# Will this change to a Trainium2 kernel pass its check?

The kernel runs 3 model parts in a row (unet, mamba780, pythia1b) on the 8 cores of one Trainium2 chip. It is written with Tile and Bass and kept as a source tree under src/, which a build step joins into one file. The check builds it, runs it in the instruction-level simulator with the race detector on, and compares the outputs with a reference. The source before the change passes.

## The change

~~~diff
--- a/src/common/vectors.py
+++ b/src/common/vectors.py
@@ -10,13 +10,13 @@
     ("dtc", "const", 4576, (96, 5), F32),
     ("vm", "const", 4608, (128, 19), F32),
     ("vp", "const", 4704, (128, 80), F32),
-    ("vrow_t", "w_pythia", 36864, (4, 512), BF),
-    ("vrow_p", "w_pythia", 38144, (80, 128), BF),
-    ("vrow_g", "w_pythia", 38400, (3, 128), BF),
-    ("vrow_h", "w_pythia", 38656, (6, 128), BF),
-    ("dtsrc", "w_pythia", 38912, (3, 6), BF),
-    ("dtrow", "w_pythia", 38944, (3, 96), BF),
-    ("headsel", "w_pythia", 39168, (6, 3, 128), F32),
+    ("vrow_t", "w_pythia", 65536, (4, 512), BF),
+    ("vrow_p", "w_pythia", 66560, (80, 128), BF),
+    ("vrow_g", "w_pythia", 66816, (3, 128), BF),
+    ("vrow_h", "w_pythia", 67072, (6, 128), BF),
+    ("dtsrc", "w_pythia", 67328, (3, 6), BF),
+    ("dtrow", "w_pythia", 67360, (3, 96), BF),
+    ("headsel", "w_pythia", 67584, (6, 3, 128), F32),
 ]
 UNET = ("g_r1", "b_r1", "b_c1c", "time", "g_r2", "b_r2", "b_c2c", "g_at", "b_at", "b_o")
 HEAD = dict(bq_own=0, bk_own=1, bv_own=2, bq_sh=3, bk_sh=4, bv_sh=5)
--- a/src/loads.py
+++ b/src/loads.py
@@ -36,15 +36,15 @@
                + [(s.wdb, s.wdb[:, 0:10, 96:128], rows(low[0:1280], 10)), (s.wdb, s.wdb[:, 10:12, 96:128], rows(low[1280:1536], 2))])
 def scores(k):
     s, i = k.s, k.i
-    return 10, repeated(s.wz, i["mamba780_w_z"][:, :], [(0, 5), (5, 10)])
+    return 8, (repeated(s.wz, i["mamba780_w_z"][:, :], [(0, 5), (5, 10)]) + by_chunk(s.pk, i["pythia1b_w_k"][:, :], 2) + by_chunk(s.pv, i["pythia1b_w_v"][:, :], 2))
 def keys(k):
-    return 13, cache(k.s.kn, k.i["pythia1b_k_past"])
+    return 15, cache(k.s.kn, k.i["pythia1b_k_past"])
+def proj(k):
+    return 2, by_chunk(k.s.po, k.i["pythia1b_w_o"][:, :], 2)
 def project(k):
-    return 7, by_chunk(k.s.wmo, k.i["mamba780_w_o"][:, :], 3) + by_chunk(k.s.pup, k.i["pythia1b_w_up"][:, :], 8)
+    return 4, by_chunk(k.s.wmo, k.i["mamba780_w_o"][:, :], 3) + by_chunk(k.s.pup, k.i["pythia1b_w_up"][:, :], 8)
 def tail(k):
-    return 2, by_chunk(k.s.pk, k.i["pythia1b_w_k"][:, :], 2)
-def tail_out(k):
-    return 4, by_chunk(k.s.pv, k.i["pythia1b_w_v"][:, :], 2)
+    return 15, cache(k.s.val, k.i["pythia1b_v_past"])
 def norm(k):
-    return 6, cache(k.s.val, k.i["pythia1b_v_past"]) + by_chunk(k.s.po, k.i["pythia1b_w_o"][:, :], 2) + by_chunk(k.s.pdown, k.i["pythia1b_w_down"][:, :], 8)
+    return 2, by_chunk(k.s.pdown, k.i["pythia1b_w_down"][:, :], 8)
 
--- a/src/mamba/output.py
+++ b/src/mamba/output.py
@@ -1,14 +1,13 @@
-from src.common import exchange, stream
+from src.common import exchange
 from src.common.types import OP, X
 from src.mamba.config import EPS, OUT, TAIL
 INNER = 3072
-def tail(k, loads):
+def tail(k):
     nc, s = k.nc, k.s
     with exchange.opened(k, [s.mg24all[:], s.ss24all[:]], 2) as cc:
         exchange.gather(k, cc, [(s.mg24all[:], s.mg24[:].rearrange("p n t -> p (n t)"), "R p f -> S p R f", None), (s.ss24all[:], s.ss24[:], "R p f -> S (R p) f", None)])
     done = {(k.pe, 2): [s.mg24all[:], s.ss24all[:], s.onesf[:], s.wmo[:]], (k.dve, 2): [s.y1t[:], s.r24[:], s.xres24[:], *k.whole(6, 7)], (k.pool, 1): [s.r24[:], s.mhalf[:]]}
     with k.tc.tile_critical(name="mamba_tail_out", done=done):
-        stream.issue(k, done, loads, [(k.pe, 1)])
         for c in range(24):
             m = nc.tensor.matmul(k.bank(6, TAIL, OUT), lhsT=s.mg24all[:, c // 3, TAIL * (c % 3) : TAIL * (c % 3) + TAIL], rhs=s.wmo[:, c, :], start=c == 0, stop=c == 23)
         m.then_inc(k.pe, 1)
@@ -19,29 +18,27 @@
         nc.gpsimd.tensor_tensor(s.r24[:, 1:2], s.r24[:, 0:1], s.mhalf[0:TAIL], OP.pow).then_inc(k.pool, 1)
         nc.vector.wait_ge(k.pool, 1)
         nc.vector.scalar_tensor_tensor(s.y1t[:], k.bank(6, TAIL, OUT), s.r24[:, 1:2], s.xres24[:], OP.mult, OP.add).then_inc(k.dve, 1)
-def everything(k):
+def scales(k):
     nc, s = k.nc, k.s
-    v = nc.vector
-    rows = [k.y1d[128 * tt : 128 * tt + 128, :] for tt in range(3)]
+    done = {(k.pool, 1): [s.r2[:], s.mhalf[:]], (k.dve, 2): [s.ssall[:], s.r2[:]]}
+    with k.tc.tile_critical(name="mamba_scales", done=done):
+        nc.vector.reduce_sum(s.r2[:, 0:3], s.ssall[:].rearrange("p r f -> p (r f)").rearrange("p (q t) -> p t q", t=3), axis=X).then_inc(k.dve, 1)
+        nc.vector.wait_ge(k.dve, 1)
+        nc.vector.tensor_scalar(s.r2[:, 0:3], s.r2[:, 0:3], 1.0 / INNER, EPS, OP.mult, OP.add).then_inc(k.dve, 1)
+        nc.gpsimd.wait_ge(k.dve, 2)
+        nc.gpsimd.tensor_tensor(s.r2[:, 3:6], s.r2[:, 0:3], s.mhalf[:].broadcast_to([128, 3]), OP.pow).then_inc(k.pool, 1)
+def block(k, tt):
+    nc, s = k.nc, k.s
+    rows, y = k.y1d[128 * tt : 128 * tt + 128, :], getattr(s, f"y1_{tt}")
     x = [s.mgall0, s.mgall1, s.mgall2]
-    with exchange.opened(k, rows, 3) as cc:
-        done = {(k.pe, 3): [*(m[:] for m in x), s.wmo[:]], (k.pool, 1): [s.r2[:], s.mhalf[:]], (k.dve, 5): [s.ssall[:], s.r2[:], s.xres[:], *k.whole(0, 2, 4)]}
-        for tt in range(3):
-            done[(k.dve, 3 + tt)] = done.get((k.dve, 3 + tt), []) + [getattr(s, f"y1_{tt}")[:]]
-        with k.tc.tile_critical(name="mamba_out", done=done):
-            v.reduce_sum(s.r2[:, 0:3], s.ssall[:].rearrange("p r f -> p (r f)").rearrange("p (q t) -> p t q", t=3), axis=X).then_inc(k.dve, 1)
-            v.wait_ge(k.dve, 1)
-            v.tensor_scalar(s.r2[:, 0:3], s.r2[:, 0:3], 1.0 / INNER, EPS, OP.mult, OP.add).then_inc(k.dve, 1)
-            nc.gpsimd.wait_ge(k.dve, 2)
-            nc.gpsimd.tensor_tensor(s.r2[:, 3:6], s.r2[:, 0:3], s.mhalf[:].broadcast_to([128, 3]), OP.pow).then_inc(k.pool, 1)
-            v.wait_ge(k.pool, 1)
-            for tt in range(3):
-                for c in range(24):
-                    m = nc.tensor.matmul(k.bank(2 * tt, 128, OUT), lhsT=x[c % 3][:, c // 3, 128 * tt : 128 * tt + 128], rhs=s.wmo[:, c, :], start=c == 0, stop=c == 23)
-                m.then_inc(k.pe, 1)
-                v.wait_ge(k.pe, tt + 1)
-                v.scalar_tensor_tensor(getattr(s, f"y1_{tt}")[:], k.bank(2 * tt, 128, OUT), s.r2[:, 3 + tt : 4 + tt], s.xres[:, tt, :], OP.mult, OP.add).then_inc(k.dve, 1)
-        exchange.gather(k, cc, [(rows[tt], getattr(s, f"y1_{tt}")[:], "R p c -> S p (R c)", None) for tt in range(3)])
-    for tt in range(3):
-        nc.sync.dma_start(out=k.o[1][128 * tt : 128 * tt + 128, :], in_=rows[tt])
+    with exchange.opened(k, [rows], 1) as cc:
+        done = {(k.pe, 1): [*(m[:] for m in x), s.wmo[:]], (k.dve, 1): [y[:], s.r2[:], s.xres[:], *k.whole(2 * (tt % 2))]}
+        with k.tc.tile_critical(name=f"mamba_out{tt}", done=done):
+            for c in range(24):
+                m = nc.tensor.matmul(k.bank(2 * (tt % 2), 128, OUT), lhsT=x[c % 3][:, c // 3, 128 * tt : 128 * tt + 128], rhs=s.wmo[:, c, :], start=c == 0, stop=c == 23)
+            m.then_inc(k.pe, 1)
+            nc.vector.wait_ge(k.pe, 1)
+            nc.vector.scalar_tensor_tensor(y[:], k.bank(2 * (tt % 2), 128, OUT), s.r2[:, 3 + tt : 4 + tt], s.xres[:, tt, :], OP.mult, OP.add).then_inc(k.dve, 1)
+        exchange.gather(k, cc, [(rows, y[:], "R p c -> S p (R c)", None)])
+    nc.sync.dma_start(out=k.o[1][128 * tt : 128 * tt + 128, :], in_=rows)
 
--- a/src/pythia/intake.py
+++ b/src/pythia/intake.py
@@ -28,7 +28,7 @@
         nc.gpsimd.tensor_tensor(s.lmv[:, 3:4], s.lmv[:, 2:3], s.mhalf[0:B], OP.pow).then_inc(k.pool, 1)
         v.wait_ge(k.pool, 1)
         v.tensor_scalar(s.pn[:], s.yg[:, 0:1536], s.lmv[:, 0:1], s.lmv[:, 3:4], OP.subtract, OP.mult).then_inc(k.dve, 1)
-        busy(k, 16, 6)
+        busy(k, 4, 6)
         nc.tensor.wait_ge(k.dve, 7)
         for c in range(12):
             m = nc.tensor.matmul(k.bank(5, 128, B, B * c), lhsT=s.pn[:, 128 * c : 128 * c + 128], rhs=s.ident[0:B, 0:B], start=True, stop=True)
--- a/src/schedule.py
+++ b/src/schedule.py
@@ -26,7 +26,7 @@
     steps.prepare(k)
     vectors.turn_pythia(k)
     m_in.prepare(k)
-    proj.output(k)
+    proj.output(k, loads.proj(k))
     m_pr.taps(k)
     cache.turn_keys(k, 0, 6, (6, 7))
 def mamba(k):
@@ -35,19 +35,22 @@
     m_in.local_moves(k)
     m_tail.tail(k, loads.tail(k))
     gates.gate(k, 0)
-    m_out.tail(k, loads.tail_out(k))
+    m_out.tail(k)
     p_in.receive(k)
-    cache.turn_keys(k, 6, 12, (6, 7))
     gates.gate(k, 1)
+def pythia(k):
+    p_in.norm(k, loads.norm(k))
     gates.gate(k, 2)
     gates.grams(k)
-def pythia(k):
-    p_in.norm(k, loads.norm(k))
-    k.nc.sync.dma_start(out=k.o[0][:, :], in_=k.y0d[:, 0:1280])
+    cache.turn_keys(k, 6, 12, (6, 7))
     ssd.mix(k)
     heads.heads(k)
     p_in.residual(k)
-    m_out.everything(k)
     p_out.down(k)
+    m_out.scales(k)
+    m_out.block(k, 0)
     p_out.finish(k)
+    m_out.block(k, 1)
+    m_out.block(k, 2)
+    k.nc.sync.dma_start(out=k.o[0][:, :], in_=k.y0d[:, 0:1280])
 
--- a/src/unet/attention.py
+++ b/src/unet/attention.py
@@ -51,9 +51,9 @@
         for tt in range(NT[h]):
             m = t.matmul(k.bank(BANKP[h], 64, 128, 128 * tt), lhsT=hd.tok[h][:, tt, :], rhs=s.ident[:], start=True, stop=True)
         m.then_inc(k.pe, 1)
-    values(0), values(1), first("s", 0, 0), first("s", 1, 0), first(0, 0, 1), turn("s"), first(0, 1, 2)
-    second("s", 0, 2), second("s", 1, 2), second("s", 2, 2), first(0, 2, 3), first(0, 3, 4), second("s", 3, 3), values(2)
-    first(1, 0, 5), first(1, 1, 6), turn(0), values(3)
+    values(0), values(1), busy(k, 8, 5), first("s", 0, 0), first("s", 1, 0), busy(k, 2, 5), first(0, 0, 1), busy(k, 2, 5)
+    turn("s"), first(0, 1, 2), busy(k, 2, 5), second("s", 0, 2), second("s", 1, 2), second("s", 2, 2), first(0, 2, 3), busy(k, 2, 6)
+    first(0, 3, 4), second("s", 3, 3), values(2), first(1, 0, 5), busy(k, 2, 6), first(1, 1, 6), busy(k, 1, 6), turn(0), values(3)
     second(0, 0, 7), second(0, 1, 7), second(0, 2, 7), mix("s"), first(1, 2, 7), second(0, 3, 9), first(1, 3, 8), back("s")
     mix(0), busy(k, 3, 6), turn(1), second(1, 0, 14), second(1, 1, 14), second(1, 2, 14), back(0), second(1, 3, 15), busy(k, 2, 6), mix(1), busy(k, 3, 6), back(1), busy(k, 6, 6)
 def scalar_engine(k, hd):
--- a/src/unet/proj.py
+++ b/src/unet/proj.py
@@ -1,9 +1,9 @@
-from src.common import exchange
+from src.common import exchange, stream
 from src.common.types import OP
 from src.common.vectors import UNET
 from src.common.warm import busy
 from src.unet.config import T
-def output(k):
+def output(k, loads):
     nc, s = k.nc, k.s
     t, v, a = nc.tensor, nc.vector, nc.scalar
     steps = [(s.wos[:, i, :], s.mixs_all[:].rearrange("p r f -> p (r f)")[:, i * T : i * T + T]) for i in range(4)]
@@ -13,6 +13,7 @@
         done = {(k.pe, 2): [s.wos[:], s.wo0[:], s.wo1[:], s.mixs_all[:], s.mix0_all[:], s.mix1_all[:]], (k.pe, 5): [s.qsel[:], s.pb[:], s.ident[:], s.ones[:], *k.whole(6)],
                 (k.dve, 1): [s.y0a[:]], (k.dve, 2): [s.y0b[:], s.x1a[:], s.x1b[:], s.uvec[:], *k.whole(0, 2)], (k.act, 3): [s.y0tok[:], s.pb[:], *k.whole(2, 4, 5)]}
         with k.tc.tile_critical(name="unet_proj", done=done):
+            stream.issue(k, done, loads, [(k.pe, 1)])
             for lo, hi in ((0, 4), (4, 12), (12, 20)):
                 if lo == 12:
                     busy(k, 12, 6)
~~~

## Review

The change moves seven vector tiles of zone w_pythia to offset 65536 and up, regroups the loads, splits mamba_out and reorders the schedule. Which files make up src/, so that the placement and schedule code can be opened?

~~~text
$ wc -l src/*
    1 src/NAME
  206 src/build.py
   33 src/common/arena.py
   74 src/common/consts.py
   25 src/common/exchange.py
   41 src/common/groupnorm.py
   29 src/common/kit.py
   28 src/common/stream.py
    2 src/common/tables.py
    8 src/common/types.py
   77 src/common/vectors.py
    6 src/common/warm.py
   49 src/loads.py
   27 src/main.py
   11 src/mamba/config.py
   22 src/mamba/gates.py
   51 src/mamba/intake.py
   46 src/mamba/output.py
   56 src/mamba/plan.py
  101 src/mamba/project.py
   77 src/mamba/ssd.py
   27 src/mamba/steps.py
   65 src/mamba/tail.py
   19 src/pythia/cache.py
    8 src/pythia/config.py
   97 src/pythia/heads.py
   53 src/pythia/intake.py
   35 src/pythia/output.py
   42 src/pythia/plan.py
   52 src/schedule.py
  105 src/unet/attention.py
    5 src/unet/config.py
   75 src/unet/conv.py
   42 src/unet/intake.py
   45 src/unet/plan.py
   53 src/unet/proj.py
   35 src/unet/qkv.py
 1728 total
~~~

The file listing gave src/schedule.py as 52 lines, and the change reorders steps in it. In which order do the steps stand before the change?

~~~text
$ cat -n src/schedule.py | sed -n '1,52p'
1	from src import loads
2	from src.common import consts, stream, vectors
3	from src.mamba import gates, intake as m_in, output as m_out, project as m_pr, ssd, steps, tail as m_tail
4	from src.pythia import cache, heads, intake as p_in, output as p_out
5	from src.unet import attention as u_at, conv, intake as u_in, proj, qkv as u_qkv
6	def run(k):
7	    with k.tc.manual_schedule():
8	        unet(k)
9	        mamba(k)
10	        pythia(k)
11	def unet(k):
12	    stream.start(k, loads.start(k), vectors.residues(k), loads.first(k))
13	    consts.first(k)
14	    consts.second(k)
15	    k.read_index()
16	    stream.vectors(k, "unet_biases", vectors.heads(k), loads.second(k))
17	    u_in.intake(k)
18	    conv.first(k, loads.conv0(k), consts.third)
19	    stream.vectors(k, "mamba_vectors", vectors.mamba(k))
20	    vectors.turn_heads(k)
21	    conv.second(k, loads.conv1(k))
22	    stream.vectors(k, "pythia_vectors", vectors.pythia(k))
23	    u_qkv.project(k, loads.qkv(k))
24	    u_at.attend(k, loads.scores(k), loads.keys(k))
25	    vectors.turn_mamba(k)
26	    steps.prepare(k)
27	    vectors.turn_pythia(k)
28	    m_in.prepare(k)
29	    proj.output(k)
30	    m_pr.taps(k)
31	    cache.turn_keys(k, 0, 6, (6, 7))
32	def mamba(k):
33	    proj.send_rows(k)
34	    m_pr.project(k, loads.project(k))
35	    m_in.local_moves(k)
36	    m_tail.tail(k, loads.tail(k))
37	    gates.gate(k, 0)
38	    m_out.tail(k, loads.tail_out(k))
39	    p_in.receive(k)
40	    cache.turn_keys(k, 6, 12, (6, 7))
41	    gates.gate(k, 1)
42	    gates.gate(k, 2)
43	    gates.grams(k)
44	def pythia(k):
45	    p_in.norm(k, loads.norm(k))
46	    k.nc.sync.dma_start(out=k.o[0][:, :], in_=k.y0d[:, 0:1280])
47	    ssd.mix(k)
48	    heads.heads(k)
49	    p_in.residual(k)
50	    m_out.everything(k)
51	    p_out.down(k)
52	    p_out.finish(k)
~~~

The file listing gave src/common/vectors.py as 77 lines, and the change moves seven of its tiles. Which code reads the moved vector tiles?

~~~text
$ cat -n src/common/vectors.py | sed -n '1,77p'
1	from src.common.types import BF, F32
2	TENSORS = [
3	    ("vrow_u", "const", 3712, (10, 160), BF),
4	    ("uvec", "const", 4032, (128, 10, 2), F32),
5	    ("vu", "const", 4384, (128, 6), F32),
6	    ("hsel", "const", 4416, (128, 2), F32),
7	    ("gam", "const", 4448, (128, 12), BF),
8	    ("gamf", "const", 4480, (128, 12), F32),
9	    ("skipv", "const", 4544, (128, 3), F32),
10	    ("dtc", "const", 4576, (96, 5), F32),
11	    ("vm", "const", 4608, (128, 19), F32),
12	    ("vp", "const", 4704, (128, 80), F32),
13	    ("vrow_t", "w_pythia", 36864, (4, 512), BF),
14	    ("vrow_p", "w_pythia", 38144, (80, 128), BF),
15	    ("vrow_g", "w_pythia", 38400, (3, 128), BF),
16	    ("vrow_h", "w_pythia", 38656, (6, 128), BF),
17	    ("dtsrc", "w_pythia", 38912, (3, 6), BF),
18	    ("dtrow", "w_pythia", 38944, (3, 96), BF),
19	    ("headsel", "w_pythia", 39168, (6, 3, 128), F32),
20	]
21	UNET = ("g_r1", "b_r1", "b_c1c", "time", "g_r2", "b_r2", "b_c2c", "g_at", "b_at", "b_o")
22	HEAD = dict(bq_own=0, bk_own=1, bv_own=2, bq_sh=3, bk_sh=4, bv_sh=5)
23	G_O = 16
24	COLS = dict(g_a=(0, 16), b_a=(16, 16), g_m=(32, 16), b_m=(48, 16), b_q=(64, 2), b_k=(66, 2), b_v=(68, 2), b_up=(70, 8), cos=(78, 1), sin=(79, 1))
25	def head(s, name):
26	    return s.vu[:, HEAD[name] : HEAD[name] + 1]
27	def residues(k):
28	    srcs = [k.i["unet_" + name] for name in UNET]
29	    return [(0, k.s.vrow_u, [(k.s.vrow_u[n : n + 1, :], src[:, :] if len(src.shape) == 2 else src[:].unsqueeze(0)) for n, src in enumerate(srcs)])]
30	def turn_residues(k):
31	    s = k.s
32	    for n in range(2):
33	        for q in range(4):
34	            m = k.nc.tensor.matmul(k.bank(6, 128, 10, 16 * n)[32 * q : 32 * q + 32], lhsT=s.vrow_u[:, 4 if n else q : 160 : 5], rhs=s.ident[0:10, 0:10], start=True, stop=True)
35	    return m
36	def heads(k):
37	    s = k.s
38	    srcs = [k.i["unet_b_" + n][:] for n in "qkv"]
39	    return [(1, s.hsel, [(s.hsel[:], k.halves[k.own_row(), :].broadcast_to([128, 2]))]),
40	            (2, s.vrow_h, [(s.vrow_h[n : n + 1, :], k.own(src, 128).unsqueeze(0)) for n, src in enumerate(srcs)]
41	             + [(s.vrow_h[n + 3 : n + 4, 0:64], k.shared(src).unsqueeze(0)) for n, src in enumerate(srcs)])]
42	def turn_heads(k):
43	    k.nc.tensor.matmul(k.bank(6, 128, 6), lhsT=k.s.vrow_h[:], rhs=k.s.ident[0:6, 0:6], start=True, stop=True)
44	    k.nc.vector.tensor_copy(k.s.vu[:], k.bank(6, 128, 6))
45	def mamba(k):
46	    s, i = k.s, k.i
47	    taps, g = i["mamba780_taps"][:, :], i["mamba780_g_a"]
48	    return [(3, s.vrow_t, [(s.vrow_t[:, 0:384], k.own(taps, 384)), (s.vrow_t[:, 480:512], taps[:, k.low()])]),
49	            (4, s.vrow_g, [(s.vrow_g[:], i["mamba780_g_o"][:].rearrange("(r c) -> r c", c=128))]),
50	            (5, s.dtsrc, [(s.dtsrc[n : n + 1, :], i["mamba780_" + name][:].unsqueeze(0)) for n, name in enumerate(("dt_bias", "a_log", "skip"))]),
51	            (6, s.gam, [(s.gam[:, 0:10], g[0:1280].rearrange("(p c) -> p c", c=10)), (s.gam[:, 10:12], g[1280:1536].rearrange("(p c) -> p c", c=2))])]
52	def turn_mamba(k):
53	    nc, s = k.nc, k.s
54	    t = nc.tensor
55	    for n in range(4):
56	        t.matmul(k.bank(6, 128, 4, 4 * n), lhsT=s.vrow_t[:, 128 * n : 128 * n + 128], rhs=s.ident[0:4, 0:4], start=True, stop=True)
57	    t.matmul(k.bank(6, 128, 3, G_O), lhsT=s.vrow_g[:], rhs=s.ident[0:3, 0:3], start=True, stop=True)
58	    nc.vector.tensor_copy(s.vm[:], k.bank(6, 128, 19))
59	    nc.vector.tensor_copy(s.gamf[:], s.gam[:])
60	    nc.vector.tensor_copy(s.dtrow[:].rearrange("r (a b) -> r a b", a=3)[:, :, 0:6], s.dtsrc[:].unsqueeze(1).broadcast_to([3, 3, 6]))
61	    t.matmul(k.bank(6, 96, 3, 32), lhsT=s.dtrow[:], rhs=s.ident[0:3, 0:3], start=True, stop=True)
62	    nc.vector.tensor_copy(s.dtc[:, 0:3], k.bank(6, 96, 3, 32))
63	    for a in range(3):
64	        t.matmul(k.bank(6, 128, 1, 40 + a), lhsT=s.headsel[:, a, :], rhs=s.dtc[0:6, 2:3], start=True, stop=True)
65	    nc.vector.tensor_copy(s.skipv[:], k.bank(6, 128, 3, 40))
66	def pythia(k):
67	    s, i = k.s, k.i
68	    rows = [(COLS[n], i["pythia1b_" + n]) for n in ("g_a", "b_a", "g_m", "b_m", "b_q", "b_k", "b_v", "b_up")]
69	    return [(7, s.vrow_p, [(s.vrow_p[r : r + n, :], src[:].rearrange("(r c) -> r c", c=128)) for (r, n), src in rows]
70	             + [(s.vrow_p[COLS[n][0] : COLS[n][0] + 1, 0:32], i["pythia1b_" + n][:, :]) for n in ("cos", "sin")])]
71	def turn_pythia(k):
72	    nc, s = k.nc, k.s
73	    c = COLS["cos"][0]
74	    nc.tensor.matmul(k.bank(6, 128, 80), lhsT=s.vrow_p[:], rhs=s.ident[0:80, 0:80], start=True, stop=True)
75	    nc.vector.tensor_copy(s.vp[:], k.bank(6, 128, 80))
76	    nc.vector.tensor_copy(s.vp[32:64, c : c + 2], s.vp[0:32, c : c + 2])
77	    nc.vector.memset(s.vp[64:128, c : c + 1], 1.0)
~~~

The manual schedule orders unet, mamba, pythia in lines 7 to 52, and the moved vector tiles sit in w_pythia. What else does src/pythia/plan.py place there, and does it meet the new offsets 65536 to 69120?

~~~text
$ cat -n src/pythia/plan.py | sed -n '1,42p'
1	from src.common.types import BF, F32
2	TENSORS = [
3	    ("pdown", "w_unet", 0, (128, 8, 2048), BF),
4	    ("pq", "w_pythia", 0, (128, 16, 256), BF),
5	    ("pk", "w_pythia", 8192, (128, 16, 256), BF),
6	    ("pv", "w_pythia", 16384, (128, 16, 256), BF),
7	    ("pup", "w_pythia", 24576, (128, 16, 1024), BF),
8	    ("kn", "w_unet", 18432, (128, 24, 256), BF),
9	    ("po", "w_pythia", 57344, (128, 2, 2048), BF),
10	    ("kt", "w_pythia", 65536, (128, 2, 24, 128), BF),
11	    ("val", "w_mamba", 18432, (128, 24, 256), BF),
12	    ("yg", "const", 5184, (24, 2048), BF),
13	    ("lst", "const", 9280, (24, 4, 6), F32),
14	    ("lmv", "const", 9376, (24, 4), F32),
15	    ("hwa", "w_mamba", 33184, (128, 16, 24), F32),
16	    ("ha", "w_mamba", 34720, (128, 16, 24), BF),
17	    ("hwm", "w_unet", 32768, (128, 16, 24), F32),
18	    ("pn", "act", 36288, (24, 1536), BF),
19	    ("hm", "act", 39360, (128, 16, 24), BF),
20	    ("qkv", "w_mamba", 30720, (128, 6, 24), F32),
21	    ("qb", "w_mamba", 31296, (128, 2, 24), BF),
22	    ("rtmp", "w_mamba", 31392, (128, 2, 24), F32),
23	    ("prod", "w_mamba", 31584, (128, 2, 24), F32),
24	    ("st", "w_mamba", 31776, (128, 24), F32),
25	    ("pex", "w_mamba", 31872, (24, 129), F32),
26	    ("pp", "w_mamba", 32416, (24, 130), BF),
27	    ("sm", "w_mamba", 32704, (24, 4), F32),
28	    ("ptk", "w_mamba", 32736, (128, 24), BF),
29	    ("dg", "w_mamba", 32800, (24, 24), BF),
30	    ("mixf", "w_mamba", 32864, (128, 2, 24), F32),
31	    ("mixk", "w_mamba", 33056, (128, 2, 24), BF),
32	    ("hid", "w_mamba", 33152, (128, 8, 24), BF),
33	    ("up", "w_pythia", 0, (128, 8, 24), F32),
34	    ("part", "w_pythia", 768, (128, 384), F32),
35	    ("parts8", "w_pythia", 2304, (128, 8, 48), F32),
36	    ("fsum", "w_pythia", 3840, (128, 48), F32),
37	    ("xb", "w_pythia", 4064, (24, 256), F32),
38	    ("bsl", "w_pythia", 5088, (24, 2, 256), BF),
39	    ("xsl", "w_pythia", 6112, (24, 256), BF),
40	    ("res", "w_pythia", 6624, (24, 256), BF),
41	    ("out2", "w_pythia", 8192, (24, 2048), BF),
42	]
~~~

kt at 65536 (12288 bytes) shares bytes with the moved vectors; vectors.py lines 39 to 77 show vrow_t, vrow_p, vrow_g, vrow_h, dtsrc, dtrow and headsel read by the turn functions. Which tiles does src/mamba/plan.py place in each zone?

~~~text
$ cat -n src/mamba/plan.py | sed -n '1,56p'
1	from src.common.types import BF, F32
2	TENSORS = [
3	    ("wz", "w_mamba", 0, (128, 12, 384), BF),
4	    ("wmo", "w_mamba", 9216, (128, 24, 192), BF),
5	    ("wu", "w_mamba", 18432, (128, 12, 384), BF),
6	    ("wdt", "w_mamba", 33024, (128, 12, 6), BF),
7	    ("wdb", "w_mamba", 33184, (128, 12, 128), BF),
8	    *[(f"xf{n}", "late", 2560 + 1536 * n, (128, 2, 384), BF) for n in range(5)],
9	    ("mgall0", "late", 0, (128, 8, 384), BF),
10	    ("mgall1", "late", 6144, (128, 8, 384), BF),
11	    ("mgall2", "w_mamba", 0, (128, 8, 384), BF),
12	    ("xg", "act", 0, (128, 12, 384), BF),
13	    ("sel5", "w_unet", 15616, (26, 5, 128), BF),
14	    ("act3", "act", 10752, (128, 3, 384), BF),
15	    ("bcall", "w_unet", 4096, (32, 8, 384), BF),
16	    ("gate", "act", 14592, (128, 3, 384), BF),
17	    ("rbc", "act", 16896, (128, 384), F32),
18	    ("parts", "act", 18432, (96, 384), BF),
19	    ("vdt", "act", 19200, (128, 3, 384), BF),
20	    ("gt", "act", 21504, (128, 768), BF),
21	    *[(f"mloc{n}", "act", 23040 + 768 * n, (128, 384), BF) for n in range(3)],
22	    ("xres", "act", 25344, (128, 3, 192), BF),
23	    *[(f"y1_{n}", "act", 26496 + 384 * n, (128, 192), BF) for n in range(3)],
24	    ("u", "act", 27648, (128, 3, 400), BF),
25	    ("ub", "act", 30048, (128, 400), BF),
26	    ("bcl", "act", 30848, (32, 384), BF),
27	    ("sq", "act", 31648, (128, 4, 384), BF),
28	    ("dtv", "act", 34720, (96, 384), F32),
29	    ("run", "act", 36256, (96, 384), F32),
30	    ("rem", "act", 37792, (96, 384), F32),
31	    ("hi", "act", 39328, (96, 384), BF),
32	    ("rt", "act", 40096, (128, 8), F32),
33	    ("dtt", "act", 40128, (128, 3, 6), F32),
34	    ("pexp", "act", 40224, (96, 6, 24), BF),
35	    ("gate24", "act", 40512, (128, 3, 24), F32),
36	    ("xres24", "late", 10240, (24, 192), BF),
37	    ("ones96", "late", 10624, (96, 384), F32),
38	    ("g24", "act", 27648, (128, 3, 24), BF),
39	    ("ex24", "act", 27808, (128, 3, 6, 24), BF),
40	    ("m24", "act", 28672, (128, 3, 6, 24), BF),
41	    ("w24", "act", 29536, (128, 3, 24), F32),
42	    ("q24", "act", 29824, (128, 3, 24), BF),
43	    ("mg24", "act", 29984, (128, 3, 24), BF),
44	    ("ss24", "act", 30144, (1, 24), F32),
45	    ("mg24all", "act", 30240, (128, 8, 72), BF),
46	    ("ss24all", "act", 31392, (8, 24), F32),
47	    ("y1t", "act", 31488, (24, 192), BF),
48	    ("r24", "act", 31872, (24, 2), F32),
49	    ("dx", "act", 27648, (128, 2, 768), BF),
50	    ("mm", "act", 30720, (128, 2, 768), BF),
51	    ("wtmp", "act", 33792, (128, 384), F32),
52	    ("msq", "act", 35328, (128, 384), BF),
53	    ("ssrow", "act", 36096, (128, 9), F32),
54	    ("ssall", "const", 9504, (128, 8, 9), F32),
55	    ("r2", "act", 36160, (128, 6), F32),
56	]
~~~

From scores to norm, the load functions of the change return the first numbers 8, 15, 2, 4, 15, 2. What does each load list hold in src/loads.py before the change, and which number goes with which?

~~~text
$ cat -n src/loads.py | sed -n '1,49p'
1	def rows(src, c):
2	    return src.rearrange("(p c) n -> p c n", c=c)
3	def taps(w, src):
4	    return [(w, w[:, j], rows(src[j], 10)) for j in (1, 0, 2)]
5	def attention(k, n, own, sh):
6	    src, w = k.i["unet_w_" + n], k.s.wqkv
7	    return [(w, w[:, :, own : own + 128], rows(k.own(src[:, :], 128), 10)), (w, w[:, :, sh : sh + 64], rows(k.shared(src[:, :]), 10))]
8	def repeated(w, src, cuts):
9	    main = rows(src[0:1280], 10)
10	    return [(w, w[:, lo:hi, :], main[:, lo:hi, :]) for lo, hi in cuts] + [(w, w[:, 10:12, :], rows(src[1280:1536], 2))]
11	def by_chunk(w, src, n):
12	    chunks = src.rearrange("(c p) n -> p c n", p=128)
13	    step = chunks.shape[1] // n
14	    return [(w, w[:, step * i : step * i + step, :], chunks[:, step * i : step * i + step, :]) for i in range(n)]
15	def cache(w, src):
16	    by_position = src[:, 0].rearrange("b s e -> s b e")
17	    return [(w, w[:, b : b + 8, :], by_position[:, b : b + 8, :]) for b in (0, 8, 16)]
18	def start(k):
19	    return 0, [(k.s.xt, k.s.xt[:], k.i["unet_x"][:, :].rearrange("(a p) c -> p a c", p=128))]
20	def first(k):
21	    return 1, taps(k.s.wc1, k.i["unet_w_c1"])
22	def second(k):
23	    return 4, attention(k, "q", 0, 256)[0:1] + attention(k, "k", 128, 320)[0:1]
24	def conv0(k):
25	    return 6, taps(k.s.wc2, k.i["unet_w_c2"]) + attention(k, "q", 0, 256)[1:] + attention(k, "k", 128, 320)[1:] + attention(k, "v", 384, 512)[0:1]
26	def conv1(k):
27	    s, out = k.s, k.i["unet_w_o"]
28	    by_head = out[0:1024, :].rearrange("(r h p) n -> h p r n", h=2, p=64)
29	    return 12, (attention(k, "v", 384, 512)[1:] + [(s.wos, s.wos[:], out[1024:1280, :].rearrange("(i p) n -> p i n", p=64)), (s.wo0, s.wo0[:], by_head[0]), (s.wo1, s.wo1[:], by_head[1])]
30	                + by_chunk(k.s.pq, k.i["pythia1b_w_q"][:, :], 2))
31	def qkv(k):
32	    s, i = k.s, k.i
33	    u, half = i["mamba780_w_u"], [(0, 5), (5, 10)]
34	    low = u[:, k.low()]
35	    return 2, (repeated(s.wdt, i["mamba780_w_dt"][:, :], [(0, 10)]) + repeated(s.wu, k.own(u[:, :], 384), half)
36	               + [(s.wdb, s.wdb[:, 0:10, 96:128], rows(low[0:1280], 10)), (s.wdb, s.wdb[:, 10:12, 96:128], rows(low[1280:1536], 2))])
37	def scores(k):
38	    s, i = k.s, k.i
39	    return 10, repeated(s.wz, i["mamba780_w_z"][:, :], [(0, 5), (5, 10)])
40	def keys(k):
41	    return 13, cache(k.s.kn, k.i["pythia1b_k_past"])
42	def project(k):
43	    return 7, by_chunk(k.s.wmo, k.i["mamba780_w_o"][:, :], 3) + by_chunk(k.s.pup, k.i["pythia1b_w_up"][:, :], 8)
44	def tail(k):
45	    return 2, by_chunk(k.s.pk, k.i["pythia1b_w_k"][:, :], 2)
46	def tail_out(k):
47	    return 4, by_chunk(k.s.pv, k.i["pythia1b_w_v"][:, :], 2)
48	def norm(k):
49	    return 6, cache(k.s.val, k.i["pythia1b_v_past"]) + by_chunk(k.s.po, k.i["pythia1b_w_o"][:, :], 2) + by_chunk(k.s.pdown, k.i["pythia1b_w_down"][:, :], 8)
~~~

The kt overlap is a hazard. Which docs pages say what tile_critical does with done?

~~~text
$ grep -rnE 'done=|tile_critical|`done`' docs
(library or docs, not printed)
~~~

The grep pointed to docs/trainium-docs/programming-models/02-tile.md, lines 118 to 160, on sections with done. Which overlapping tensors are tracked?

~~~text
$ cat -n docs/trainium-docs/programming-models/02-tile.md | sed -n '116,176p'
(library or docs, not printed)
~~~

02-tile.md (line 154) takes tensors as aliases where alloc_sbuf_tensor_at gave them common bytes and different names, except for a tensor with an SBTensorHandle of the kernel's own making; their accesses, unless both lie in one body, are ordered as if they overlapped in a single tensor, whichever bytes they touch. pdown, w_unet 0 to 32768, covers kn, 18432 to 30720. What does turn_keys(6, 12), now after norm, read?

~~~text
$ cat -n src/pythia/cache.py | sed -n '1,19p'
1	def turn_keys(k, first, last, banks):
2	    nc, s = k.nc, k.s
3	    n = last - first
4	    done = {(k.pe, n): [s.kn[:], s.ident[:]], (k.act, n - n // 2): [s.kt[:], *k.whole(banks[0])], (k.dve, n // 2): [s.kt[:], *k.whole(banks[1])]}
5	    with k.tc.tile_critical(name=f"pythia_keys{first}", done=done):
6	        for i in range(n):
7	            g = first + i
8	            if i >= 2:
9	                nc.tensor.wait_ge(k.dve if i % 2 else k.act, i // 2)
10	            for q in range(4):
11	                m = nc.tensor.matmul(k.bank(banks[i % 2], 128, 128, 128 * q), lhsT=s.kn[:, 2 * g + q // 2, 128 * (q % 2) : 128 * (q % 2) + 128], rhs=s.ident[:], start=True, stop=True)
12	            m.then_inc(k.pe, 1)
13	            src = k.bank(banks[i % 2]).rearrange("p (q e s) -> p e q s", q=2, e=2)
14	            if i % 2:
15	                nc.vector.wait_ge(k.pe, i + 1)
16	                nc.vector.tensor_copy(s.kt[:, :, 2 * g : 2 * g + 2, :], src).then_inc(k.dve, 1)
17	            else:
18	                nc.scalar.wait_ge(k.pe, i + 1)
19	                nc.scalar.copy(s.kt[:, :, 2 * g : 2 * g + 2, :], src).then_inc(k.act, 1)
~~~

In the changed schedule norm, with the pdown load, precedes gate 2, grams and turn_keys(6, 12). Under which gate does src/pythia/intake.py issue its loads in norm, and which tiles does it name?

~~~text
$ cat -n src/pythia/intake.py | sed -n '1,53p'
1	import concourse.bass as bass
2	from src.common import exchange, stream
3	from src.common.types import OP
4	from src.common.vectors import COLS
5	from src.common.warm import busy
6	from src.pythia.config import B, EPS
7	def receive(k):
8	    s = k.s
9	    dst = s.yg[:, 0:1536].rearrange("b (r f) -> b r f", r=8)
10	    with exchange.opened(k, [dst], 1) as cc:
11	        exchange.gather(k, cc, [(dst, s.y1t[:], "R p f -> S p R f", None)])
12	def norm(k, loads):
13	    nc, s = k.nc, k.s
14	    v = nc.vector
15	    used = [s.yg[:], s.lst[:], s.lmv[:], s.pn[:], s.hwa[:], s.hwm[:], s.vp[:]]
16	    done = {(k.pe, 1): [s.pn[:], s.ident[:], s.ones[:], *k.whole(6)], (k.dve, 10): [s.ha[:]], (k.dve, 14): [s.hm[:], *used, *k.whole(5)], (k.pool, 1): [s.lmv[:], s.mhalf[:]]}
17	    with k.tc.tile_critical(name="pythia_norm", done=done):
18	        stream.issue(k, done, loads, [(k.dve, 1)])
19	        for c in range(3):
20	            v.bn_stats(s.lst[:, c, :], s.yg[:, 512 * c : 512 * c + 512]).then_inc(k.dve, 1)
21	        v.wait_ge(k.dve, 1)
22	        v.tensor_copy(s.lst[:, 3, :], s.lst[:, 0, :]).then_inc(k.dve, 1)
23	        v.wait_ge(k.dve, 4)
24	        v.bn_aggr(s.lmv[:, 0:2], s.lst[:]).then_inc(k.dve, 1)
25	        v.wait_ge(k.dve, 5)
26	        v.tensor_scalar(s.lmv[:, 2:3], s.lmv[:, 1:2], EPS, None, OP.add).then_inc(k.dve, 1)
27	        nc.gpsimd.wait_ge(k.dve, 6)
28	        nc.gpsimd.tensor_tensor(s.lmv[:, 3:4], s.lmv[:, 2:3], s.mhalf[0:B], OP.pow).then_inc(k.pool, 1)
29	        v.wait_ge(k.pool, 1)
30	        v.tensor_scalar(s.pn[:], s.yg[:, 0:1536], s.lmv[:, 0:1], s.lmv[:, 3:4], OP.subtract, OP.mult).then_inc(k.dve, 1)
31	        busy(k, 16, 6)
32	        nc.tensor.wait_ge(k.dve, 7)
33	        for c in range(12):
34	            m = nc.tensor.matmul(k.bank(5, 128, B, B * c), lhsT=s.pn[:, 128 * c : 128 * c + 128], rhs=s.ident[0:B, 0:B], start=True, stop=True)
35	        m.then_inc(k.pe, 1)
36	        v.wait_ge(k.pe, 1)
37	        turned = k.bank(5, 128, 12 * B).rearrange("p (c b) -> p c b", b=B)
38	        for n, (dst, hw, g, b) in enumerate(((s.ha, s.hwa, "g_a", "b_a"), (s.hm, s.hwm, "g_m", "b_m"))):
39	            g0, b0 = COLS[g][0], COLS[b][0]
40	            for lo, hi in ((0, 12), (12, 16)):
41	                v.tensor_tensor(hw[:, lo:hi, :], turned[:, 0 : hi - lo, :], s.vp[:, g0 + lo : g0 + hi].unsqueeze(2).broadcast_to([128, hi - lo, B]), OP.mult).then_inc(k.dve, 1)
42	            v.wait_ge(k.dve, 9 + 3 * n)
43	            v.tensor_tensor(dst[:], hw[:], s.vp[:, b0 : b0 + 16].unsqueeze(2).broadcast_to([128, 16, B]), OP.add).then_inc(k.dve, 1)
44	        v.tensor_copy(s.yg[:, 1536:2048], s.yg[:, 0:512]).then_inc(k.dve, 1)
45	def residual(k):
46	    nc, s = k.nc, k.s
47	    for n, name in enumerate(("b_o", "b_down")):
48	        nc.sync.dma_start(out=s.bsl[:, n, :], in_=k.i["pythia1b_" + name][:].unsqueeze(0).broadcast_to([B, 256]))
49	    nc.sync.dma_start(out=s.xsl[:], in_=s.yg[:, bass.ds(k.pid * 256, 256)])
50	    with k.tc.tile_critical(name="pythia_residual", done={(k.dve, 2): [s.xb[:], s.bsl[:], s.xsl[:]]}):
51	        nc.vector.tensor_tensor(s.xb[:], s.bsl[:, 0, :], s.bsl[:, 1, :], OP.add).then_inc(k.dve, 1)
52	        nc.vector.wait_ge(k.dve, 1)
53	        nc.vector.tensor_tensor(s.xb[:], s.xb[:], s.xsl[:], OP.add).then_inc(k.dve, 1)
~~~

The pdown range also covers bcall, w_unet 4096 to 10240. Which tiles do gate and grams in src/mamba/gates.py read, given that gate 2 and grams now stand after norm?

~~~text
$ cat -n src/mamba/gates.py | sed -n '1,22p'
1	from src.common.types import FN
2	from src.mamba.config import CHUNKS, ORDER, PAIRS, T
3	def gate(k, n):
4	    nc, s = k.nc, k.s
5	    done = {(k.pe, 1): [s.wz[:], s.xg[:]], (k.dve, 1): [s.rbc[:], *k.whole(2)], (k.act, 1): [s.gate[:], s.wtmp[:]]}
6	    with k.tc.tile_critical(name=f"mamba_gate{n}", done=done):
7	        for i, c in enumerate(ORDER):
8	            m = nc.tensor.matmul(k.bank(2 + n % 2, 128, T), lhsT=s.wz[:, c, 128 * n : 128 * n + 128], rhs=s.xg[:, c, :], start=i == 0, stop=i == CHUNKS - 1)
9	        m.then_inc(k.pe, 1)
10	        nc.vector.wait_ge(k.pe, 1)
11	        nc.vector.tensor_mul(s.wtmp[:], k.bank(2 + n % 2, 128, T), s.rbc[:]).then_inc(k.dve, 1)
12	        nc.scalar.wait_ge(k.dve, 1)
13	        nc.scalar.activation(s.gate[:, n, :], s.wtmp[:], FN.Silu).then_inc(k.act, 1)
14	def grams(k):
15	    nc, s = k.nc, k.s
16	    with k.tc.tile_critical(name="mamba_grams", done={(k.pe, 1): [s.bcall[:]], (k.act, 1): [s.gt[:], *k.whole(0)]}):
17	        for b, at, n in PAIRS:
18	            for q in range(4):
19	                m = nc.tensor.matmul(k.bank(0, 128, n, at), lhsT=s.bcall[:, q, 128 * b : 128 * b + 128], rhs=s.bcall[:, 4 + q, T - n : T], start=q == 0, stop=q == 3)
20	        m.then_inc(k.pe, 1)
21	        nc.scalar.wait_ge(k.pe, 1)
22	        nc.scalar.copy(s.gt[:], k.bank(0, 128, 768)).then_inc(k.act, 1)
~~~

gates.py line 19 reads bcall in grams and cache.py line 11 reads kn in turn_keys(6, 12), both after norm in the new order; pdown's eight units cover both ranges. Is there any other writer of bcall or kn in src/ that could restore them after norm's pdown load?

~~~text
$ grep -rnE 's\.bcall|s\.kn\b|s\.pdown' src
src/mamba/gates.py:16:    with k.tc.tile_critical(name="mamba_grams", done={(k.pe, 1): [s.bcall[:]], (k.act, 1): [s.gt[:], *k.whole(0)]}):
src/mamba/gates.py:19:                m = nc.tensor.matmul(k.bank(0, 128, n, at), lhsT=s.bcall[:, q, 128 * b : 128 * b + 128], rhs=s.bcall[:, 4 + q, T - n : T], start=q == 0, stop=q == 3)
src/mamba/tail.py:10:    done = {(k.pe, 8): [*every, s.bcall[:], s.nsel[:], s.negmask[:], s.dtv[:], s.identf[:], *k.whole(0, 2, 4, 5, 6)], (k.act, 1): [s.ex24[:], *k.whole(4)],
src/mamba/tail.py:25:                m = t.matmul(k.bank(3, 128, TAIL, TAIL * b), lhsT=s.bcall[:, q, 128 * b : 128 * b + 128], rhs=s.bcall[:, 4 + q, CUT:T], start=q == 0, stop=q == 3)
src/mamba/project.py:91:    with exchange.opened(k, [s.bcall[:]], 1) as cc:
src/mamba/project.py:101:        exchange.gather(k, cc, [(s.bcall[:], s.bcl[:], "R p f -> S p R f", None)])
src/pythia/output.py:8:        done = {(k.pe, 1): [s.pdown[:], s.hid[:], s.po[:], s.mixk[:]], (k.dve, 1): [s.part[:], *k.whole(7)]}
src/pythia/output.py:12:                    t.matmul(k.bank(7, 128, B, B * n), lhsT=s.pdown[:, c, 128 * n : 128 * n + 128], rhs=s.hid[:, c, :], start=n == 0 and c == 0, stop=False, skip_group_check=True)
src/pythia/cache.py:4:    done = {(k.pe, n): [s.kn[:], s.ident[:]], (k.act, n - n // 2): [s.kt[:], *k.whole(banks[0])], (k.dve, n // 2): [s.kt[:], *k.whole(banks[1])]}
src/pythia/cache.py:11:                m = nc.tensor.matmul(k.bank(banks[i % 2], 128, 128, 128 * q), lhsT=s.kn[:, 2 * g + q // 2, 128 * (q % 2) : 128 * (q % 2) + 128], rhs=s.ident[:], start=True, stop=True)
src/loads.py:41:    return 13, cache(k.s.kn, k.i["pythia1b_k_past"])
src/loads.py:49:    return 6, cache(k.s.val, k.i["pythia1b_v_past"]) + by_chunk(k.s.po, k.i["pythia1b_w_o"][:, :], 2) + by_chunk(k.s.pdown, k.i["pythia1b_w_down"][:, :], 8)
~~~

The grep over src/ showed bcall gathered in project.py line 101 and kn loaded in loads.py line 41, with no other writer named there. Does the check end at the reads of bcall or kn after the pdown load?

## Verdict

1. The change moves norm, with pdown's eight units, ahead of gate 2, grams and turn_keys(6, 12).
2. pdown fills w_unet 0 to 32768 (pythia/plan.py line 3). bcall lies at 4096 to 10240 (mamba/plan.py line 15), kn at 18432 to 30720 (pythia/plan.py line 8).
3. Before, grams (gates.py line 19) and turn_keys(6, 12) (cache.py line 11) read them ahead of norm. Tile ordered the load after these reads as aliases (02-tile.md line 154).
4. Now the alias rule orders the reads after the load. bcall is written in project.py line 101 and kn in loads.py line 41, both earlier; the grep shows no later refill. grams reads pdown's bytes; kn batches 12 to 23 (24576 to 30720) are lost too.
5. The moved vectors share kt's bytes from 65536; turn_heads, turn_mamba and turn_pythia precede turn_keys(0, 6), whose writes of kt Tile orders behind their reads (line 154).
6. ssd.py and heads.py were not read; a cycle there stays open but is unlikely. The reads in step 4 weigh most and likely stop the simulator.

Forecast: bad read.

## The check

~~~text
tile_stack_unet_mamba780_pythia1b.py: 35 modules, 1559 lines
E   concourse.bass_interp.WorkerFailure: Worker process crashed during simulation: 1 (exit code 1), 2 (exit code 1), 3 (exit code 1), 4 (exit code 1), 5 (exit code 1), 6 (exit code 1), 7 (exit code 1), 8 (exit code 1)
E   Worker 1 raised RuntimeError: Attempt to read data for sbuf tensor timed_kernel/bcall_195 (id: 109) accessed memory that's potentially conflicting with
E     - timed_kernel/pdown_240 (debug: Some(OpDebugInfo(OpDebugInfoData { op_name: None, tensorizer_id: None, filename: Some("tile_stack_unet_mamba780_pythia1b.py"), lineno: Some(1378), bass_funcname: Some("common_arena__place"), kernel_name: Some("test_tile_stack_unet_mamba780_pythia1b:timed_kernel"), 
E    [len(self.mem_ids) = 192]
E   caused by RuntimeError: in instruction I-2358: OpDebugInfo(OpDebugInfoData { op_name: None, tensorizer_id: None, filename: Some("tile_stack_unet_mamba780_pythia1b.py"), lineno: Some(305), bass_funcname: Some("mamba_gates__grams"), kernel_name: Some("test_tile_stack_unet_mamba780_pythia1b:timed_kernel"), 
E   (The other workers' errors are in this exception's `raised`, and on stderr.)
1 failed
~~~

## Finding the cause

The check showed grams reading bcall bytes last written through pdown, as step 4 of the verdict said. A patch can keep norm early and order pdown after grams and turn_keys(6, 12). Which conflicts or warnings does check.log name besides bcall?

~~~text
$ grep -rnE 'potentially conflicting|Attempt to read|uninit|[Ww]arning|Race' check.log
33:RuntimeError: Attempt to read data for sbuf tensor timed_kernel/bcall_195 (id: 109) accessed memory that's potentially conflicting with
53:RuntimeError: Attempt to read data for sbuf tensor timed_kernel/bcall_195 (id: 109) accessed memory that's potentially conflicting with
73:RuntimeError: Attempt to read data for sbuf tensor timed_kernel/bcall_195 (id: 109) accessed memory that's potentially conflicting with
93:RuntimeError: Attempt to read data for sbuf tensor timed_kernel/bcall_195 (id: 109) accessed memory that's potentially conflicting with
113:RuntimeError: Attempt to read data for sbuf tensor timed_kernel/bcall_195 (id: 109) accessed memory that's potentially conflicting with
133:RuntimeError: Attempt to read data for sbuf tensor timed_kernel/bcall_195 (id: 109) accessed memory that's potentially conflicting with
153:RuntimeError: Attempt to read data for sbuf tensor timed_kernel/bcall_195 (id: 109) accessed memory that's potentially conflicting with
173:RuntimeError: Attempt to read data for sbuf tensor timed_kernel/bcall_195 (id: 109) accessed memory that's potentially conflicting with
190:E   Worker 1 raised RuntimeError: Attempt to read data for sbuf tensor timed_kernel/bcall_195 (id: 109) accessed memory that's potentially conflicting with
~~~

ssd.mix now follows turn_keys(6, 12) and precedes heads, and its file was not read before the verdict. Which tiles and queues does src/mamba/ssd.py use, and could pdown be issued next to it?

~~~text
$ cat -n src/mamba/ssd.py | sed -n '1,77p'
1	from src.common import exchange
2	from src.common.types import FN, OP
3	from src.common.vectors import G_O
4	from src.mamba.config import HEADS, PAIRS, T
5	D, Y, SS = (1, 2, 4, 6, 9, 11), (3, 5, 7, 10, 12, 14), (8, 13, 15)
6	E, SQ = (1, 2, 3, 5, 6, 8), (4, 7, 9)
7	MM, W = (1, 2, 3, 7, 8, 12), (4, 9, 13)
8	def tensor_engine(k):
9	    s, t = k.s, k.nc.tensor
10	    def d(h):
11	        if h >= 2:
12	            t.wait_ge(k.act, E[h - 2])
13	        for b, at, n in PAIRS:
14	            out = k.bank(2 * (h % 2), 128, n, at)
15	            t.matmul(out, lhsT=s.sel[:, h, :], rhs=s.parts[:, T - n : T], start=True, stop=False)
16	            t.matmul(out, lhsT=s.parts[:, 128 * b : 128 * b + 128], rhs=s.nsel[:, h : h + 1].broadcast_to([96, n]), start=False, stop=False)
17	            m = t.matmul(k.bank(2 * (h % 2), 128, 128, at), lhsT=s.ident[:], rhs=s.negmask[:], start=False, stop=True)
18	        m.then_inc(k.pe, 1)
19	    def y(h):
20	        t.wait_ge(k.dve, MM[h])
21	        for i, (b, at, n) in enumerate(sorted(PAIRS)):
22	            m = t.matmul(k.bank(4 + h // 2 % 2, 128, n, T - n)[64 * (h % 2) : 64 * (h % 2) + 64], lhsT=s.vdt[:, b, 64 * h : 64 * h + 64], rhs=s.mm[:, h % 2, at : at + n],
23	                         start=i == 0, stop=i == 2)
24	        m.then_inc(k.pe, 1)
25	    def ss(a):
26	        t.wait_ge(k.act, SQ[a])
27	        for tt in range(3):
28	            m = t.matmul(k.bank(6, 128, 1, 3 * a + tt), lhsT=s.msq[:, 128 * tt : 128 * tt + 128], rhs=s.ones[:, 0:1], start=True, stop=True)
29	        m.then_inc(k.pe, 1)
30	    d(0), d(1), y(0), d(2), y(1), d(3), y(2), ss(0), d(4), y(3), d(5), y(4), ss(1), y(5), ss(2)
31	def scalar_engine(k):
32	    s, a = k.s, k.nc.scalar
33	    def exp(h):
34	        a.wait_ge(k.pe, D[h])
35	        if h >= 2:
36	            a.wait_ge(k.dve, MM[h - 2])
37	        a.activation(s.dx[:, h % 2, :], k.bank(2 * (h % 2), 128, 768), FN.Exp).then_inc(k.act, 1)
38	    def square(n):
39	        a.wait_ge(k.dve, W[n] + 1)
40	        if n:
41	            a.wait_ge(k.pe, SS[n - 1])
42	        a.activation(s.msq[:], s.wtmp[:], FN.Square).then_inc(k.act, 1)
43	    exp(0), exp(1), exp(2), square(0), exp(3), exp(4), square(1), exp(5), square(2)
44	def vector_engine(k):
45	    s, v = k.s, k.nc.vector
46	    def mm(h):
47	        v.wait_ge(k.act, E[h])
48	        if h >= 2:
49	            v.wait_ge(k.pe, Y[h - 2])
50	        v.tensor_mul(s.mm[:, h % 2, :], s.dx[:, h % 2, :], s.gt[:]).then_inc(k.dve, 1)
51	    def tile(n):
52	        v.wait_ge(k.pe, Y[2 * n + 1])
53	        if n:
54	            v.wait_ge(k.act, SQ[n - 1])
55	        v.scalar_tensor_tensor(s.wtmp[:], s.act3[:, n, :], s.skipv[:, n : n + 1], k.bank(4 + n % 2, 128, T), OP.mult, OP.add).then_inc(k.dve, 1)
56	        v.wait_ge(k.dve, W[n])
57	        v.tensor_mul(s.wtmp[:], s.wtmp[:], s.gate[:, n, :]).then_inc(k.dve, 1)
58	        v.wait_ge(k.dve, W[n] + 1)
59	        v.tensor_scalar(getattr(s, f"mloc{n}")[:], s.wtmp[:], s.vm[:, G_O + n : G_O + n + 1], None, OP.mult).then_inc(k.dve, 1)
60	    mm(0), mm(1), mm(2), tile(0), mm(3), mm(4), tile(1), mm(5), tile(2)
61	    v.wait_ge(k.pe, SS[2])
62	    v.tensor_copy(s.ssrow[:], k.bank(6, 128, 9)).then_inc(k.dve, 1)
63	def mix(k):
64	    s = k.s
65	    dst = [s.mgall0, s.mgall1, s.mgall2, s.ssall]
66	    src = [s.mloc0, s.mloc1, s.mloc2, s.ssrow]
67	    with exchange.opened(k, [d[:] for d in dst], 4) as cc:
68	        inner = [s.dx[:], s.mm[:], s.wtmp[:], s.msq[:]]
69	        done = {(k.pe, 15): [*inner, s.sel[:], s.nsel[:], s.parts[:], s.ident[:], s.negmask[:], s.vdt[:], s.ones[:]], (k.act, 9): [*inner, *k.whole(0, 2)],
70	                (k.dve, 16): [*inner, s.gt[:], s.act3[:], s.skipv[:], s.gate[:], s.vm[:], s.ssrow[:], *k.whole(4, 5, 6)]}
71	        for n in range(3):
72	            done[(k.dve, W[n] + 2)] = [src[n][:]]
73	        with k.tc.tile_critical(name="mamba_mix", done=done):
74	            tensor_engine(k)
75	            scalar_engine(k)
76	            vector_engine(k)
77	        exchange.gather(k, cc, [(d[:], x[:], "R p f -> S p R f", None) for d, x in zip(dst, src)])
~~~

heads runs before down, the reader of pdown in output.py line 12. Which tiles does src/pythia/heads.py use, and does any of them lie in w_unet 0 to 32768 or clash with a later pdown load?

~~~text
$ cat -n src/pythia/heads.py | sed -n '1,80p'
1	from src.common.tables import ahead
2	from src.common.types import FN, OP, X
3	from src.common.vectors import COLS
4	from src.pythia.config import B, CHUNKS, S, SCALE, UP
5	def tensor_engine(k):
6	    s, t = k.s, k.nc.tensor
7	    def columns(n):
8	        w, e = (s.pq, s.pk, s.pv)[n // 2], n % 2
9	        for c in range(CHUNKS):
10	            m = t.matmul(k.bank(6 if n < 4 else 4, 128, B, B * (n % 4)), lhsT=w[:, c, 128 * e : 128 * e + 128], rhs=s.ha[:, c, :], start=c == 0, stop=c == CHUNKS - 1)
11	        return m
12	    def hidden(tiles):
13	        for n in tiles:
14	            for c in range(CHUNKS):
15	                m = t.matmul(k.bank(7, 128, B, B * n), lhsT=s.pup[:, c, 128 * n : 128 * n + 128], rhs=s.hm[:, c, :], start=c == 0, stop=c == CHUNKS - 1)
16	        return m
17	    for n in range(4):
18	        m = columns(n)
19	    m.then_inc(k.pe, 1)
20	    for n in (4, 5):
21	        m = columns(n)
22	    m.then_inc(k.pe, 1)
23	    t.wait_ge(k.dve, 1)
24	    t.matmul(k.bank(5, 128, 2 * B).rearrange("p (n b) -> p n b", b=B), lhsT=s.pswap[:], rhs=s.qkv[:, 0:4:2, :], start=True, stop=True).then_inc(k.pe, 1)
25	    hidden(range(0, 4)).then_inc(k.pe, 1)
26	    t.wait_ge(k.dve, 4)
27	    for b in range(B):
28	        for e in range(2):
29	            m = t.matmul(k.bank(5, 128, 1, b), lhsT=s.kt[:, e, b, :], rhs=s.qb[:, e, b : b + 1], start=e == 0, stop=e == 1)
30	    m.then_inc(k.pe, 1)
31	    hidden(range(4, 6))
32	    t.wait_ge(k.dve, 6)
33	    for e in range(2):
34	        t.matmul(k.bank(6, B, 1, S), lhsT=s.prod[:, e, :], rhs=s.onesf[:, 0:1], start=e == 0, stop=e == 1)
35	    t.wait_ge(k.dve, 7)
36	    t.matmul(k.bank(6, B, S), lhsT=s.st[:], rhs=s.identf[:], start=True, stop=True).then_inc(k.pe, 1)
37	    hidden(range(6, 8)).then_inc(k.pe, 1)
38	    t.wait_ge(k.dve, 10)
39	    t.matmul(k.bank(5, 128, B), lhsT=s.pp[:, 0:S], rhs=s.ident[0:B, 0:B], start=True, stop=True)
40	    t.wait_ge(k.dve, 11)
41	    t.matmul(k.bank(5, 128, B, 32), lhsT=s.ones[0:B, :], rhs=s.dg[:], start=True, stop=True).then_inc(k.pe, 1)
42	    t.wait_ge(k.dve, 12)
43	    for b in range(B):
44	        for e in range(2):
45	            m = t.matmul(k.bank(6, 128, 1, B * e + b), lhsT=s.val[:, b, 128 * e : 128 * e + 128], rhs=s.ptk[:, b : b + 1], start=True, stop=True)
46	    m.then_inc(k.pe, 1)
47	def vector_engine(k):
48	    s, v = k.s, k.nc.vector
49	    bq, bu = COLS["b_q"][0], COLS["b_up"][0]
50	    cos, sin = (s.vp[:, COLS[n][0] : COLS[n][0] + 1] for n in ("cos", "sin"))
51	    turned = s.qkv[:, 0:4:2, :]
52	    def biased(dst, bank, n0, n, b0):
53	        src = k.bank(bank, 128, B * n, B * n0).rearrange("p (n b) -> p n b", b=B)
54	        v.tensor_tensor(dst, src, s.vp[:, b0 : b0 + n].unsqueeze(2).broadcast_to([128, n, B]), OP.add).then_inc(k.dve, 1)
55	    v.wait_ge(k.pe, 1)
56	    biased(s.qkv[:, 0:4, :], 6, 0, 4, bq)
57	    v.wait_ge(k.pe, 3)
58	    v.tensor_scalar(s.rtmp[:], k.bank(5, 128, 2 * B).rearrange("p (n b) -> p n b", b=B), sin, None, OP.mult).then_inc(k.dve, 1)
59	    v.wait_ge(k.dve, 2)
60	    v.scalar_tensor_tensor(turned, turned, cos, s.rtmp[:], OP.mult, OP.add).then_inc(k.dve, 1)
61	    v.wait_ge(k.dve, 3)
62	    v.tensor_scalar(s.qb[:], s.qkv[:, 0:2, :], SCALE, None, OP.mult).then_inc(k.dve, 1)
63	    v.scalar_tensor_tensor(s.prod[:], s.qkv[:, 0:2, :], SCALE, s.qkv[:, 2:4, :], OP.mult, OP.mult).then_inc(k.dve, 1)
64	    v.wait_ge(k.pe, 2)
65	    biased(s.qkv[:, 4:6, :], 4, 0, 2, bq + 4)
66	    v.wait_ge(k.pe, 5)
67	    v.tensor_copy(s.st[:], k.bank(5, 128, B)).then_inc(k.dve, 1)
68	    v.wait_ge(k.pe, 6)
69	    v.reduce_max(s.sm[:, 0:1], k.bank(6, B, S + 1), axis=X, negate=True).then_inc(k.dve, 1)
70	    v.wait_ge(k.act, 1)
71	    v.reciprocal(s.sm[:, 2:3], s.sm[:, 1:2]).then_inc(k.dve, 1)
72	    v.wait_ge(k.dve, 9)
73	    v.tensor_scalar(s.pp[:, 0 : S + 1], s.pex[:], s.sm[:, 2:3], None, OP.mult).then_inc(k.dve, 1)
74	    v.wait_ge(k.dve, 10)
75	    v.tensor_scalar(s.dg[:], s.ident[0:B, 0:B], s.pp[:, S : S + 1], None, OP.mult).then_inc(k.dve, 1)
76	    v.wait_ge(k.pe, 8)
77	    v.tensor_copy(s.ptk[:], k.bank(5, 128, B)).then_inc(k.dve, 1)
78	    v.tensor_tensor(s.mixf[:], s.qkv[:, 4:6, :], k.bank(5, 128, B, 32).unsqueeze(1).broadcast_to([128, 2, B]), OP.mult).then_inc(k.dve, 1)
79	    biased(s.up[:], 7, 0, UP, bu)
80	    v.wait_ge(k.pe, 9)
~~~

A patch has to match the source as changed. How do the lines of src/schedule.py stand now, from the imports to the end of pythia?

~~~text
$ cat -n src/schedule.py | sed -n '1,60p'
1	from src import loads
2	from src.common import consts, stream, vectors
3	from src.mamba import gates, intake as m_in, output as m_out, project as m_pr, ssd, steps, tail as m_tail
4	from src.pythia import cache, heads, intake as p_in, output as p_out
5	from src.unet import attention as u_at, conv, intake as u_in, proj, qkv as u_qkv
6	def run(k):
7	    with k.tc.manual_schedule():
8	        unet(k)
9	        mamba(k)
10	        pythia(k)
11	def unet(k):
12	    stream.start(k, loads.start(k), vectors.residues(k), loads.first(k))
13	    consts.first(k)
14	    consts.second(k)
15	    k.read_index()
16	    stream.vectors(k, "unet_biases", vectors.heads(k), loads.second(k))
17	    u_in.intake(k)
18	    conv.first(k, loads.conv0(k), consts.third)
19	    stream.vectors(k, "mamba_vectors", vectors.mamba(k))
20	    vectors.turn_heads(k)
21	    conv.second(k, loads.conv1(k))
22	    stream.vectors(k, "pythia_vectors", vectors.pythia(k))
23	    u_qkv.project(k, loads.qkv(k))
24	    u_at.attend(k, loads.scores(k), loads.keys(k))
25	    vectors.turn_mamba(k)
26	    steps.prepare(k)
27	    vectors.turn_pythia(k)
28	    m_in.prepare(k)
29	    proj.output(k, loads.proj(k))
30	    m_pr.taps(k)
31	    cache.turn_keys(k, 0, 6, (6, 7))
32	def mamba(k):
33	    proj.send_rows(k)
34	    m_pr.project(k, loads.project(k))
35	    m_in.local_moves(k)
36	    m_tail.tail(k, loads.tail(k))
37	    gates.gate(k, 0)
38	    m_out.tail(k)
39	    p_in.receive(k)
40	    gates.gate(k, 1)
41	def pythia(k):
42	    p_in.norm(k, loads.norm(k))
43	    gates.gate(k, 2)
44	    gates.grams(k)
45	    cache.turn_keys(k, 6, 12, (6, 7))
46	    ssd.mix(k)
47	    heads.heads(k)
48	    p_in.residual(k)
49	    p_out.down(k)
50	    m_out.scales(k)
51	    m_out.block(k, 0)
52	    p_out.finish(k)
53	    m_out.block(k, 1)
54	    m_out.block(k, 2)
55	    k.nc.sync.dma_start(out=k.o[0][:, :], in_=k.y0d[:, 0:1280])
~~~

ssd.py and heads.py showed no tile of w_unet 0 to 32768 used between turn_keys(6, 12) and down, and schedule.py has norm at line 42. Can pdown load in a section of its own after turn_keys, with norm kept early?

The message names a read of bcall in mamba_gates__grams that finds bytes last written through pdown. pdown fills w_unet 0 to 32768 and bcall 4096 to 10240. The changed schedule.py puts p_in.norm, which issues loads.norm with pdown's eight units, at line 42, ahead of grams at line 44 and turn_keys(6, 12) at line 45. By the alias rule the load waits for tail's earlier read and grams waits for the load, after which bcall is gone. The second half of kn, 24576 to 30720, is lost to turn_keys in the same way. The patch keeps norm early and issues pdown in a section after turn_keys, where bcall and kn have had their last reads.

~~~diff
--- a/src/pythia/intake.py
+++ b/src/pythia/intake.py
@@ -1,5 +1,5 @@
 import concourse.bass as bass
-from src.common import exchange, stream
+from src.common import exchange
 from src.common.types import OP
 from src.common.vectors import COLS
 from src.common.warm import busy
@@ -9,13 +9,12 @@
     dst = s.yg[:, 0:1536].rearrange("b (r f) -> b r f", r=8)
     with exchange.opened(k, [dst], 1) as cc:
         exchange.gather(k, cc, [(dst, s.y1t[:], "R p f -> S p R f", None)])
-def norm(k, loads):
+def norm(k):
     nc, s = k.nc, k.s
     v = nc.vector
     used = [s.yg[:], s.lst[:], s.lmv[:], s.pn[:], s.hwa[:], s.hwm[:], s.vp[:]]
     done = {(k.pe, 1): [s.pn[:], s.ident[:], s.ones[:], *k.whole(6)], (k.dve, 10): [s.ha[:]], (k.dve, 14): [s.hm[:], *used, *k.whole(5)], (k.pool, 1): [s.lmv[:], s.mhalf[:]]}
     with k.tc.tile_critical(name="pythia_norm", done=done):
-        stream.issue(k, done, loads, [(k.dve, 1)])
         for c in range(3):
             v.bn_stats(s.lst[:, c, :], s.yg[:, 512 * c : 512 * c + 512]).then_inc(k.dve, 1)
         v.wait_ge(k.dve, 1)
--- a/src/schedule.py
+++ b/src/schedule.py
@@ -39,10 +39,11 @@
     p_in.receive(k)
     gates.gate(k, 1)
 def pythia(k):
-    p_in.norm(k, loads.norm(k))
+    p_in.norm(k)
     gates.gate(k, 2)
     gates.grams(k)
     cache.turn_keys(k, 6, 12, (6, 7))
+    stream.vectors(k, "pythia_down_weights", [], loads.norm(k))
     ssd.mix(k)
     heads.heads(k)
     p_in.residual(k)
~~~

The kernel likely passes: grams and turn_keys read bcall and kn before pdown overwrites them, and the alias rule makes the load wait for both reads. A remaining risk is a hazard behind the first failure that the stopped run hid.

~~~text
tile_stack_unet_mamba780_pythia1b.py: 35 modules, 1559 lines
Relative error of output 0 in the simulator: 3.061e-03
Relative error of output 1 in the simulator: 4.607e-03
Relative error of output 2 in the simulator: 5.397e-03
1 passed
~~~

The fix was run again with one part left out at a time (lines of the changed kernel):
- src/pythia/intake.py:2: not needed, the check passes without it.
- src/pythia/intake.py:12: needed; without it: E   TypeError: pythia_intake__norm() missing 1 required positional argument: 'loads'
- src/pythia/intake.py:18: needed; without it: E   NameError: name 'loads' is not defined
- src/schedule.py:42: needed; without it: E   TypeError: pythia_intake__norm() takes 1 positional argument but 2 were given
- src/schedule.py:46: needed; without it: E   concourse.bass_interp.WorkerFailure: Worker process crashed during simulation: 1 (exit code 1), 2 (exit code 1), 3 (exit code 1), 4 (exit code 1), 5 (exit code 1), 6 (exit code 1), 7 (exit code 1)

What is left of the fix, which passes:

~~~diff
--- a/src/pythia/intake.py
+++ b/src/pythia/intake.py
@@ -9,13 +9,12 @@
     dst = s.yg[:, 0:1536].rearrange("b (r f) -> b r f", r=8)
     with exchange.opened(k, [dst], 1) as cc:
         exchange.gather(k, cc, [(dst, s.y1t[:], "R p f -> S p R f", None)])
-def norm(k, loads):
+def norm(k):
     nc, s = k.nc, k.s
     v = nc.vector
     used = [s.yg[:], s.lst[:], s.lmv[:], s.pn[:], s.hwa[:], s.hwm[:], s.vp[:]]
     done = {(k.pe, 1): [s.pn[:], s.ident[:], s.ones[:], *k.whole(6)], (k.dve, 10): [s.ha[:]], (k.dve, 14): [s.hm[:], *used, *k.whole(5)], (k.pool, 1): [s.lmv[:], s.mhalf[:]]}
     with k.tc.tile_critical(name="pythia_norm", done=done):
-        stream.issue(k, done, loads, [(k.dve, 1)])
         for c in range(3):
             v.bn_stats(s.lst[:, c, :], s.yg[:, 512 * c : 512 * c + 512]).then_inc(k.dve, 1)
         v.wait_ge(k.dve, 1)
--- a/src/schedule.py
+++ b/src/schedule.py
@@ -39,10 +39,11 @@
     p_in.receive(k)
     gates.gate(k, 1)
 def pythia(k):
-    p_in.norm(k, loads.norm(k))
+    p_in.norm(k)
     gates.gate(k, 2)
     gates.grams(k)
     cache.turn_keys(k, 6, 12, (6, 7))
+    stream.vectors(k, "pythia_down_weights", [], loads.norm(k))
     ssd.mix(k)
     heads.heads(k)
     p_in.residual(k)
~~~

## Why

The change to src/schedule.py traces p_in.norm, which issues pdown's eight load units, ahead of gates.grams and cache.turn_keys(k, 6, 12). pdown fills w_unet 0 to 32768. bcall lies at 4096 to 10240, and batches 12 to 23 of kn, which turn_keys(6, 12) reads, lie at 24576 to 30720. In the changed run, the read of bcall in mamba_gates__grams found bytes last written through pdown. With norm still early and the pdown load in a section of its own after turn_keys(6, 12), the check passed. The runs do not isolate kn: the message names bcall, and the passing version moved the load behind both reads at once.

In these runs, the kernel failed with the pdown load traced before grams read bcall on shared bytes, and passed with the load traced after grams and turn_keys(6, 12).

Read before the verdict: src/schedule.py:1-52, src/common/vectors.py:1-77, src/pythia/plan.py:1-42, src/mamba/plan.py:1-56, src/loads.py:1-49, docs/trainium-docs/programming-models/02-tile.md:116-176, src/pythia/cache.py:1-19, src/pythia/intake.py:1-53, src/mamba/gates.py:1-22.
